# Will this change to a Trainium2 kernel pass its check?

The kernel runs 3 model parts in a row (bertl, olmo1, exaone) on the 8 cores of one Trainium2 chip. It is written with Tile and Bass and kept as a source tree under src/, which a build step joins into one file. The check builds it, runs it in the instruction-level simulator with the race detector on, and compares the outputs with a reference. The source before the change passes.

## The change

~~~diff
--- a/src/bertl/close.py
+++ b/src/bertl/close.py
@@ -1,7 +1,7 @@
 from src.bertl.config import A, B, EPS
 from src.common import rows
-from src.common.base import ALU, P
-from src.common.order import end
+from src.common.base import P
+from src.common.order import after, end
 def run(k, name, chunks):
     nc, t, g = k.nc, k.t, A if name == "A" else B
     ve, pe = k.ve[3], k.pe[3]
@@ -9,21 +9,20 @@
     z, y0, tmp = (t[f"b_{n}{name}"] for n in ("z", "y0", "st"))
     each = 8 // len(chunks)
     with k.section(f"b_close{name}") as ends:
+        rows.add_rows(k, bank, g.width, t[f"b_x1{name}"], t[f"b_bd{name}"])
         blocks = g.width // P
         for b in range(blocks):
             for r in range(8):
                 for q in range(g.parts):
                     c = q * blocks + b
                     src = t[chunks[c // each]][:].rearrange("p r (b c) -> p r b c", c=g.tok)
-                    ins = nc.tensor.matmul(bank[q * g.tok : (q + 1) * g.tok, b * P : (b + 1) * P], src[:, r, c % each, :], t["ident"][:], start=r == 0, stop=r == 7)
+                    ins = nc.tensor.matmul(bank[q * g.tok : (q + 1) * g.tok, b * P : (b + 1) * P], src[:, r, c % each, :], t["ident"][:], start=False, stop=r == 7, skip_group_check=True)
         pe.up(ins)
-        nc.vector.wait_ge(pe.sem, pe.n)
-        ve.up(nc.vector.tensor_tensor(z[:], bank[:, 0 : g.width], z[:], ALU.add))
-        nc.vector.wait_ge(ve.sem, ve.n)
-        mean, rstd = rows.stats(k, z[:], g, tmp[:], sbank, EPS)
-        rows.center(k, y0[:], z[:], mean, rstd)
-        rows.gain(k, y0[:], y0[:], t[f"b_gm{name}"][:], t[f"b_bm{name}"][:])
+        after(nc.vector, pe)
+        rowz = bank[:, 0 : g.width]
+        mean, rstd = rows.stats(k, rowz, g, tmp[:], sbank, EPS)
+        rows.apply(k, y0[:], rowz, mean, rstd, t[f"b_gm{name}"][:], t[f"b_bm{name}"][:], z[:])
         end(ends, ve, z, y0, tmp, bank, sbank, t[f"b_gm{name}"], t[f"b_bm{name}"], t["eps5"])
-        end(ends, pe, *(t[c] for c in chunks), t["ident"], t[g.mean])
+        end(ends, pe, *(t[c] for c in chunks), t["ident"], t[g.mean], t[f"b_x1{name}"], t[f"b_bd{name}"])
         end(ends, k.po[2], t["half"])
 
--- a/src/bertl/out.py
+++ b/src/bertl/out.py
@@ -1,38 +1,32 @@
 from src.bertl.config import EPS, GROUPS
 from src.common import rows
-from src.common.base import ALU
-from src.common.order import end
+from src.common.order import after, end
 BANKS = {"A": (0, 1, 2), "B": (3, 4, 5)}
 def project(k):
     nc, t, made = k.nc, k.t, k.pe[0]
     with k.section("b_project") as ends:
         for name, g in GROUPS:
+            rows.add_rows(k, k.bank[BANKS[name][0]], g.width, t[f"b_xo{name}"], t[f"b_bo{name}"])
+        for name, g in GROUPS:
             col = 0 if name == "A" else 64
             bank = k.bank[BANKS[name][0]]
             for r in range(8):
                 for q in range(g.parts):
-                    ins = nc.tensor.matmul(bank[q * g.tok : (q + 1) * g.tok, 0 : g.width], t["b_got"][:, r, col : col + g.tok], t[f"b_wo{r // 2}"][:, r % 2, q * g.width : (q + 1) * g.width], start=r == 0, stop=r == 7)
+                    ins = nc.tensor.matmul(bank[q * g.tok : (q + 1) * g.tok, 0 : g.width], t["b_got"][:, r, col : col + g.tok], t[f"b_wo{r // 2}"][:, r % 2, q * g.width : (q + 1) * g.width], start=False, stop=r == 7, skip_group_check=True)
             made.up(ins)
-            end(ends, made, bank)
-        end(ends, made, t["b_got"], *(t[f"b_wo{i}"] for i in range(4)))
+            end(ends, made, bank, t[f"b_xo{name}"], t[f"b_bo{name}"])
+        end(ends, made, t["b_got"], t["ident"], *(t[f"b_wo{i}"] for i in range(4)))
 def norm(k, name, g):
     nc, t = k.nc, k.t
     ve, pe = k.ve[3], k.pe[3]
     bank, sbank, fbank = (k.bank[i] for i in BANKS[name])
     z, x1, tmp = (t[f"b_{n}{name}"] for n in ("z", "x1", "st"))
     with k.section(f"b_norm{name}") as ends:
-        ve.up(nc.vector.tensor_tensor(z[:], t[f"b_xo{name}"][:], t[f"b_bo{name}"][:], ALU.add))
-        nc.vector.wait_ge(ve.sem, ve.n)
-        ve.up(nc.vector.tensor_tensor(z[:], bank[:, 0 : g.width], z[:], ALU.add))
-        nc.vector.wait_ge(ve.sem, ve.n)
-        mean, rstd = rows.stats(k, z[:], g, tmp[:], sbank, EPS)
-        rows.center(k, x1[:], z[:], mean, rstd)
-        rows.gain(k, x1[:], x1[:], t[f"b_ga{name}"][:], t[f"b_ba{name}"][:])
+        rowz = bank[:, 0 : g.width]
+        mean, rstd = rows.stats(k, rowz, g, tmp[:], sbank, EPS)
+        rows.apply(k, x1[:], rowz, mean, rstd, t[f"b_ga{name}"][:], t[f"b_ba{name}"][:], z[:])
         rows.flip(k, t[f"b_x1t{name}"][:], x1[:], fbank, g.width)
-        flipped = ve.n
-        ve.up(nc.vector.tensor_tensor(z[:], x1[:], t[f"b_bd{name}"][:], ALU.add))
-        end(ends, ve, t[f"b_x1t{name}"], at=flipped)
-        end(ends, ve, z, x1, tmp, bank, sbank, fbank, *(t[f"b_{n}{name}"] for n in ("xo", "bo", "ga", "ba", "bd")), t["eps5"])
+        end(ends, ve, z, x1, tmp, t[f"b_x1t{name}"], bank, sbank, fbank, t[f"b_ga{name}"], t[f"b_ba{name}"], t["eps5"])
         end(ends, pe, t["ident"], t[g.mean])
         end(ends, k.po[2], t["half"])
 
--- a/src/common/rows.py
+++ b/src/common/rows.py
@@ -1,5 +1,6 @@
 from dataclasses import dataclass
 from src.common.base import ALU
+from src.common.order import after
 @dataclass(frozen=True)
 class Group:
     tok: int
@@ -12,29 +13,31 @@
     nc, t, ve, pe, po = k.nc, k.t, k.ve[3], k.pe[3], k.po[2]
     st, mv, m, r = tmp[:, 0:6], tmp[:, 6:8], tmp[:, 8:10], tmp[:, 10:11]
     ve.up(nc.vector.bn_stats(st, z))
-    nc.vector.wait_ge(ve.sem, ve.n)
+    after(nc.vector, ve)
     ve.up(nc.vector.bn_aggr(mv, st))
-    nc.vector.wait_ge(ve.sem, ve.n)
+    after(nc.vector, ve)
     ve.up(nc.vector.scalar_tensor_tensor(mv[:, 1:2], mv[:, 0:1], mv[:, 0:1], mv[:, 1:2], ALU.mult, ALU.add))
-    nc.tensor.wait_ge(ve.sem, ve.n)
+    after(nc.tensor, ve)
     pe.up(nc.tensor.matmul(bank[:, 0:2], t[g.mean][:], mv, start=True, stop=True))
-    nc.vector.wait_ge(pe.sem, pe.n)
+    after(nc.vector, pe)
     ve.up(nc.vector.tensor_tensor(m, bank[:, 0:2], t[eps][:], ALU.add))
-    nc.vector.wait_ge(ve.sem, ve.n)
+    after(nc.vector, ve)
     ve.up(nc.vector.scalar_tensor_tensor(r, m[:, 0:1], m[:, 0:1], m[:, 1:2], ALU.mult, ALU.subtract, reverse1=True))
-    nc.gpsimd.wait_ge(ve.sem, ve.n)
+    after(nc.gpsimd, ve)
     po.up(nc.gpsimd.tensor_tensor(r, r, t["half"][:], ALU.pow))
-    nc.vector.wait_ge(po.sem, po.n)
     return m[:, 0:1], r
-def center(k, out, z, mean, rstd):
-    ve = k.ve[3]
-    ve.up(k.nc.vector.tensor_scalar(out, z, mean, rstd, ALU.subtract, ALU.mult))
-    k.nc.vector.wait_ge(ve.sem, ve.n)
-def gain(k, out, z, g, b):
-    ve = k.ve[3]
-    ve.up(k.nc.vector.tensor_tensor(out, z, g, ALU.mult))
-    k.nc.vector.wait_ge(ve.sem, ve.n)
-    ve.up(k.nc.vector.tensor_tensor(out, out, b, ALU.add))
+def apply(k, out, z, mean, rstd, gain, bias, scratch):
+    nc, ve = k.nc, k.ve[3]
+    ve.up(nc.vector.scalar_tensor_tensor(scratch, z, mean, gain, ALU.subtract, ALU.mult))
+    after(nc.vector, ve)
+    after(nc.vector, k.po[2])
+    if bias is None:
+        ve.up(nc.vector.tensor_scalar(out, scratch, rstd, None, ALU.mult))
+    else:
+        ve.up(nc.vector.scalar_tensor_tensor(out, scratch, rstd, bias, ALU.mult, ALU.add))
+def add_rows(k, bank, width, *tensors):
+    for i, x in enumerate(tensors):
+        k.nc.tensor.matmul(bank[:, 0:width], k.t["ident"][:], x[:], start=i == 0, stop=False, skip_group_check=True)
 def flip(k, out, src, bank, width):
     nc, t, ve, pe = k.nc, k.t, k.ve[3], k.pe[3]
     n = width // 128
--- a/src/olmo1/enter.py
+++ b/src/olmo1/enter.py
@@ -1,5 +1,6 @@
 from src.common import rows
-from src.common.order import end
+from src.common.base import ALU
+from src.common.order import after, end
 from src.olmo1.config import ENTRY, EPS
 def run(k):
     nc, t = k.nc, k.t
@@ -7,7 +8,8 @@
     y, n0 = t["b_y0A"], t["o_n0"]
     with k.section("o_enter") as ends:
         mean, rstd = rows.stats(k, y[:], ENTRY, t["o_st0"][:], k.bank[2], EPS)
-        rows.center(k, n0[:], y[:], mean, rstd)
+        after(nc.vector, k.po[2])
+        ve.up(nc.vector.tensor_scalar(n0[:], y[:], mean, rstd, ALU.subtract, ALU.mult))
         rows.flip(k, t["o_nt"][:], n0[:], k.bank[5], 512)
         end(ends, ve, y, n0, t["o_nt"], t["o_st0"], k.bank[2], k.bank[5], t["eps6"])
         end(ends, pe, t["ident"], t["mean2"])
--- a/src/olmo1/ffn.py
+++ b/src/olmo1/ffn.py
@@ -1,32 +1,40 @@
 from src.common.base import ACT, ALU, P
-from src.common.order import end
+from src.common.order import after, end
 def gate_up(k, name, lo, hi):
     nc, t = k.nc, k.t
-    gated, upped = k.pe[0], k.pe[1]
+    made = {"g": k.pe[0], "u": k.pe[1]}
     acted, done = k.ac[0], k.ve[0]
     hg, hid, sg = t[f"o_hg{name}"], t["o_hid"], t["o_sg"]
     with k.section(f"o_up{name}{lo}") as ends:
-        for i, j in enumerate(range(lo, hi)):
-            pair = k.bank[2 * (j % 2)], k.bank[2 * (j % 2) + 1]
-            for bank, n, count, free in ((pair[0], "g", gated, acted), (pair[1], "u", upped, done)):
-                if i >= 2:
-                    nc.tensor.wait_ge(free.sem, i - 1)
-                for kt in range(16):
-                    q, b = divmod(kt, 4)
-                    at = b * P + q * 32
-                    ins = nc.tensor.matmul(bank[:, 0:256], t[f"o_w{n}{kt // 2}"][:, kt % 2, j * P : (j + 1) * P], hg[:, :, at : at + 32], start=kt == 0, stop=kt == 15)
-                count.up(ins)
-            nc.scalar.wait_ge(gated.sem, i + 1)
-            if i >= 2:
-                nc.scalar.wait_ge(done.sem, i - 1)
-            acted.up(nc.scalar.activation(sg[:, j % 2, :], pair[0][:, 0:256], ACT.Silu))
-            nc.vector.wait_ge(upped.sem, i + 1)
-            nc.vector.wait_ge(acted.sem, i + 1)
-            done.up(nc.vector.tensor_tensor(hid[:, j, :], pair[1][:, 0:256], sg[:, j % 2, :], ALU.mult))
-        end(ends, upped, hg, *(t[f"o_w{n}{i}"] for n in "gu" for i in range(8)))
-        used = {j % 2 for j in range(lo, hi)}
-        end(ends, acted, *(k.bank[2 * u] for u in used))
-        end(ends, done, hid, sg, *(k.bank[2 * u + 1] for u in used))
+        used = set()
+        for u in range(lo, hi):
+            j, n = u // 2, "gu"[u % 2]
+            bank, free = k.bank[u % 4], (acted, done)[u % 2]
+            if u - 4 >= lo:
+                nc.tensor.wait_ge(free.sem, free.n - 1)
+            for kt in range(16):
+                q, b = divmod(kt, 4)
+                at = b * P + q * 32
+                ins = nc.tensor.matmul(bank[:, 0:256], t[f"o_w{n}{kt // 2}"][:, kt % 2, j * P : (j + 1) * P], hg[:, :, at : at + 32], start=kt == 0, stop=kt == 15)
+            made[n].up(ins)
+            used.add((n, u % 4))
+            if n == "g":
+                after(nc.scalar, made["g"])
+                if u - 3 >= lo:
+                    nc.scalar.wait_ge(done.sem, done.n - 1)
+                acted.up(nc.scalar.activation(sg[:, j % 2, :], bank[:, 0:256], ACT.Silu))
+            else:
+                after(nc.vector, made["u"])
+                if u > lo:
+                    after(nc.vector, acted)
+                done.up(nc.vector.tensor_tensor(hid[:, j, :], bank[:, 0:256], sg[:, j % 2, :], ALU.mult))
+        last = made["gu"[(hi - 1) % 2]]
+        end(ends, last, hg)
+        for n in {n for n, _ in used}:
+            end(ends, made[n], *(t[f"o_w{n}{i}"] for i in range(8)))
+            end(ends, acted if n == "g" else done, sg, *(k.bank[b] for m, b in used if m == n))
+        if done.n:
+            end(ends, done, hid)
 def down(k, name, lo, hi):
     nc, t = k.nc, k.t
     made, by_ve, by_ac = k.pe[2], k.ve[1], k.ac[1]
@@ -49,6 +57,7 @@
                 by_ac.up(nc.scalar.copy(to[:, :, c % 8, :], src))
         end(ends, made, hid, *(t[f"o_wd{j}"] for j in range(8)))
         n = min(hi - lo, 4)
-        end(ends, by_ve, out, *(k.bank[i] for i in range(1, n, 2)))
+        if n > 1:
+            end(ends, by_ve, out, *(k.bank[i] for i in range(1, n, 2)))
         end(ends, by_ac, out, *(k.bank[i] for i in range(0, n, 2)))
 
--- a/src/olmo1/out.py
+++ b/src/olmo1/out.py
@@ -1,33 +1,34 @@
 from src.common import rows
-from src.common.base import ALU
-from src.common.order import end
+from src.common.order import after, end
 from src.olmo1.config import EPS, G
 BANKS = {"A": (0, 1, 2), "B": (3, 4, 7)}
 def project(k):
     nc, t, made = k.nc, k.t, k.pe[0]
     with k.section("o_project") as ends:
+        for name in "AB":
+            rows.add_rows(k, k.bank[BANKS[name][0]], 512, t[f"o_yd{name}"])
         for name, col in (("A", 0), ("B", 32)):
             bank = k.bank[BANKS[name][0]]
             for i in range(16):
                 h, r = divmod(i, 8)
                 for q in range(4):
-                    ins = nc.tensor.matmul(bank[q * 32 : q * 32 + 32, :], t[f"o_got{h}"][:, r, col : col + 32], t[f"o_wo{2 * r + h}"][:, q * 512 : q * 512 + 512], start=i == 0, stop=i == 15)
+                    ins = nc.tensor.matmul(bank[q * 32 : q * 32 + 32, :], t[f"o_got{h}"][:, r, col : col + 32], t[f"o_wo{2 * r + h}"][:, q * 512 : q * 512 + 512], start=False, stop=i == 15, skip_group_check=True)
             made.up(ins)
-            end(ends, made, bank)
-        end(ends, made, t["o_got0"], t["o_got1"], *(t[f"o_wo{i}"] for i in range(16)))
+            end(ends, made, bank, t[f"o_yd{name}"])
+        end(ends, made, t["o_got0"], t["o_got1"], t["ident"], *(t[f"o_wo{i}"] for i in range(16)))
 def norm(k, name):
     nc, t = k.nc, k.t
-    ve, pe = k.ve[3], k.pe[3]
+    ve, pe, kept = k.ve[3], k.pe[3], k.ac[3]
     bank, sbank, fbank = (k.bank[i] for i in BANKS[name])
     x1, h2, tmp = (t[f"o_{n}{name}"] for n in ("x1", "h2", "st"))
     with k.section(f"o_norm{name}") as ends:
-        ve.up(nc.vector.tensor_tensor(x1[:], bank[:], t[f"o_yd{name}"][:], ALU.add))
-        nc.vector.wait_ge(ve.sem, ve.n)
-        mean, rstd = rows.stats(k, x1[:], G, tmp[:], sbank, EPS)
-        rows.center(k, h2[:], x1[:], mean, rstd)
-        ve.up(nc.vector.tensor_tensor(h2[:], h2[:], t["o_gm"][:], ALU.mult))
+        mean, rstd = rows.stats(k, bank[:], G, tmp[:], sbank, EPS)
+        rows.apply(k, h2[:], bank[:], mean, rstd, t["o_gm"][:], None, t["o_u"][:])
+        after(nc.scalar, ve)
+        kept.up(nc.scalar.copy(x1[:], bank[:]))
         rows.flip(k, t[f"o_ht{name}"][:], h2[:], fbank, 512)
-        end(ends, ve, x1, h2, tmp, t[f"o_ht{name}"], bank, sbank, fbank, t[f"o_yd{name}"], t["o_gm"], t["eps6"])
+        end(ends, ve, h2, tmp, t[f"o_ht{name}"], sbank, fbank, t["o_u"], t["o_gm"], t["eps6"])
+        end(ends, kept, x1, bank)
         end(ends, pe, t["ident"], t["mean4"])
         end(ends, k.po[2], t["half"])
 
--- a/src/olmo1/plan.py
+++ b/src/olmo1/plan.py
@@ -22,6 +22,7 @@
     rows += [(f"o_wu{i}", (67 + 4 * i) * KB, (P, 2, 1024), BF, "o_qkv", "o_upB") for i in range(8)]
     rows += [(f"o_wd{j}", (99 + 4 * j) * KB, (P, 2048), BF, "o_ffnA", "o_downB") for j in range(8)]
     rows += [("o_gm", 175 * KB, (P, 512), BF, "o_attend", "o_out"), ("o_hid", 131 * KB, (P, 8, 256), BF, "o_ffnA", "o_downB")]
+    rows += [("o_u", 195 * KB, (P, 512), F32, "o_out", "o_out")]
     rows += [("o_sg", 163 * KB, (P, 2, 256), BF, "o_ffnA", "o_upB")]
     for i, n in enumerate("AB"):
         rows += [
--- a/src/schedule.py
+++ b/src/schedule.py
@@ -28,8 +28,8 @@
     b_loads.second(k)
     o_loads.projections(k)
     b_flip.run(k)
+    b_attend.run(k)
     o_tables.run(k)
-    b_attend.run(k)
     with meeting(k, [t["b_got"]]) as m:
         scatter(m, 0, t["b_got"][:], t["b_mix"][:])
     o_fold.run(k, "q")
@@ -107,51 +107,51 @@
 def group_b(k):
     t = k.t
     e_loads.small(k)
-    o_ffn.gate_up(k, "B", 0, 1)
+    o_ffn.gate_up(k, "B", 0, 2)
     o_close.run(k, "A")
     with meeting(k, [t["e_xg"]], "e") as m:
         e_qkv.enter(k)
         gather(m, 0, t["e_xg"][:], t["e_xs"][:])
-    o_ffn.gate_up(k, "B", 1, 3)
+    o_ffn.gate_up(k, "B", 2, 5)
     e_qkv.run(k)
-    o_ffn.gate_up(k, "B", 3, 4)
+    o_ffn.gate_up(k, "B", 5, 8)
     e_attend.turn(k)
-    o_ffn.gate_up(k, "B", 4, 5)
+    o_ffn.gate_up(k, "B", 8, 9)
     e_attend.scores(k)
     e_loads.tiles(k, "e_wg", "exaone_w_gate")
-    o_ffn.gate_up(k, "B", 5, 6)
+    o_ffn.gate_up(k, "B", 9, 12)
     e_attend.flip(k)
-    o_ffn.gate_up(k, "B", 6, 7)
     e_attend.mix(k)
     e_loads.tiles(k, "e_wu", "exaone_w_up")
-    o_ffn.gate_up(k, "B", 7, 8)
-    e_loads.tiles(k, "e_wd", "exaone_w_down")
+    o_ffn.gate_up(k, "B", 12, 13)
     with meeting(k, [t["e_parts0"]], "e") as m:
         e_out.partial(k, "a", "e_wo", 2, "e_mT")
         gather(m, 0, t["e_parts0"][:], t["e_part"][:])
+    o_ffn.gate_up(k, "B", 13, 16)
+    send_rows(k, "A")
+    e_loads.tiles(k, "e_wd", "exaone_w_down")
+    store_rows(k, "A")
+    e_out.total(k, "a", "e_parts0")
+    o_ffn.down(k, "B", 0, 2)
+    e_out.add_norm(k, "a", 16)
     with meeting(k, [t["o_yg0"]]) as m:
-        o_ffn.down(k, "B", 0, 4)
-        o_ffn.down(k, "B", 4, 8)
+        o_ffn.down(k, "B", 2, 6)
+        e_ffn.run(k)
+        o_ffn.down(k, "B", 6, 8)
         scatter(m, 0, t["o_yg0"][:], t["o_yp0"][:])
-    e_out.total(k, "a", "e_parts0")
-    o_ffn.down(k, "B", 8, 10)
-    e_out.add_norm(k, "a", 16)
-    o_ffn.down(k, "B", 10, 12)
-    e_ffn.run(k)
-    o_ffn.down(k, "B", 12, 14)
     with meeting(k, [t["e_parts1"]], "e") as m:
         e_out.partial(k, "m", "e_wd", 4, "e_hid")
         gather(m, 0, t["e_parts1"][:], t["e_part"][:])
     with meeting(k, [t["o_yg1"]]) as m:
+        o_ffn.down(k, "B", 8, 13)
+        e_out.total(k, "m", "e_parts1")
+        o_ffn.down(k, "B", 13, 14)
+        e_out.add_norm(k, "m", 32)
         o_ffn.down(k, "B", 14, 16)
         scatter(m, 0, t["o_yg1"][:], t["o_yp1"][:])
-    send_rows(k, "A")
-    e_out.total(k, "m", "e_parts1")
-    e_out.add_norm(k, "m", 32)
+    e_close.run(k)
+    k.stores.put(k.outs[2][:, :], t["e_row"][:].rearrange("i h p c -> i (h p c)"))
     o_close.run(k, "B")
     send_rows(k, "B")
-    e_close.run(k)
-    store_rows(k, "A")
-    k.stores.put(k.outs[2][:, :], t["e_row"][:].rearrange("i h p c -> i (h p c)"))
     store_rows(k, "B")
 
~~~

## Review

The change moves residual and bias additions from the vector engine into PSUM accumulation, keeps z only as scratch, adds o_u at 195 KB, counts gate_up in new steps and reorders the schedule. This look asks what src/schedule.py holds in its first part, to see the order of loads, meetings and sections.

~~~text
$ cat -n src/schedule.py | sed -n '1,80p'
1	from src.bertl import attend as b_attend, close as b_close, ffn as b_ffn, flip as b_flip, loads as b_loads, out as b_out
2	from src.bertl import plan as b_plan
3	from src.bertl.config import GROUPS
4	from src.common import consts
5	from src.common.base import BF
6	from src.common.exchange import gather, meeting, scatter
7	from src.common.first import Stores, to_first
8	from src.exaone import attend as e_attend, close as e_close, ffn as e_ffn, keys as e_keys, loads as e_loads, out as e_out
9	from src.exaone import plan as e_plan, qkv as e_qkv
10	from src.olmo1 import attend as o_attend, close as o_close, enter as o_enter, ffn as o_ffn, fold as o_fold, loads as o_loads, out as o_out
11	from src.olmo1 import plan as o_plan, qkv as o_qkv, tables as o_tables
12	LIFE = ["start", "b_flip", "b_qkv", "b_attend", "b_out", "b_up", "b_down", "b_close", "o_enter", "e_keys", "o_qkv", "o_attend", "o_out"]
13	LIFE += ["o_ffnA", "o_closeA", "e_qkv", "e_attend", "e_flip", "e_mix", "o_upB", "e_out", "e_norm", "e_ffn", "o_downB", "o_closeB", "e_close", "end"]
14	def place(k, arena):
15	    for table in (consts.table("start", "end"), b_plan.table(), o_plan.table(), e_plan.table()):
16	        arena.place(table, LIFE)
17	def run(k):
18	    k.stores = Stores(k)
19	    bertl(k)
20	    olmo1(k)
21	    group_b(k)
22	def bertl(k):
23	    t = k.t
24	    b_loads.first(k)
25	    consts.make(k.nc, t)
26	    b_loads.vectors(k)
27	    o_loads.first(k)
28	    b_loads.second(k)
29	    o_loads.projections(k)
30	    b_flip.run(k)
31	    o_tables.run(k)
32	    b_attend.run(k)
33	    with meeting(k, [t["b_got"]]) as m:
34	        scatter(m, 0, t["b_got"][:], t["b_mix"][:])
35	    o_fold.run(k, "q")
36	    b_out.project(k)
37	    with meeting(k, [t["b_xgA"], t["b_xgB"]]) as m:
38	        for i, (n, g) in enumerate(GROUPS):
39	            b_out.norm(k, n, g)
40	            gather(m, i, t[f"b_xg{n}"][:], t[f"b_x1t{n}"][:])
41	    o_fold.run(k, "k")
42	    o_fold.run(k, "v")
43	    o_loads.output(k, 0, 8, gate=k.pe[0])
44	    e_loads.past(k, "k")
45	    b_ffn.up(k, "A")
46	    with meeting(k, [t[f"b_yg{i}"] for i in range(3)]) as m:
47	        for i in range(2):
48	            b_ffn.down(k, "A", 4 * i, 4 * i + 4, t[f"b_yp{i}"])
49	            scatter(m, i, t[f"b_yg{i}"][:], t[f"b_yp{i}"][:])
50	        b_ffn.up(k, "B")
51	        b_ffn.down(k, "B", 0, 8, t["b_yp2"])
52	        scatter(m, 2, t["b_yg2"][:], t["b_yp2"][:])
53	    o_loads.hidden(k, "g", gate=k.pe[3])
54	    b_close.run(k, "A", ["b_yg0", "b_yg1"])
55	    with meeting(k, [t["o_ng"]]) as m:
56	        o_enter.run(k)
57	        gather(m, 0, t["o_ng"][:], t["o_nt"][:])
58	    b_close.run(k, "B", ["b_yg2"])
59	    o_enter.residual(k)
60	    e_keys.run(k)
61	def olmo1(k):
62	    t = k.t
63	    o_loads.output(k, 8, 16, gate=k.pe[0])
64	    o_loads.hidden(k, "u")
65	    o_qkv.run(k)
66	    y0 = {n: k.nc.dram_tensor(f"y0{n}", [8, 128, g.width], BF) for n, g in GROUPS}
67	    with meeting(k, list(y0.values()), "first0") as m:
68	        for i, n in enumerate("AB"):
69	            to_first(k, m, i, y0[n][:, :, :], lambda r: [(y0[n][r, :, :], t[f"b_y0{n}"][:])])
70	    o_loads.gain(k)
71	    o_attend.run(k)
72	    with meeting(k, [t["o_got0"], t["o_got1"]]) as m:
73	        for h in range(2):
74	            scatter(m, h, t[f"o_got{h}"][:], t[f"o_mix{h}"][:])
75	    o_out.project(k)
76	    with meeting(k, [t["o_hgA"], t["o_hgB"]]) as m:
77	        for i, n in enumerate("AB"):
78	            o_out.norm(k, n)
79	            gather(m, i, t[f"o_hg{n}"][:], t[f"o_ht{n}"][:])
80	    o_loads.down(k, gate=k.pe[0])
~~~

The first part showed the LIFE order, the three functions that run calls (bertl, olmo1, group_b) and gates on k.pe[0] and k.pe[3]. This look asks what the rest of src/schedule.py does, above all olmo1 group A and group_b before the change.

~~~text
$ cat -n src/schedule.py | sed -n '80,159p'
80	    o_loads.down(k, gate=k.pe[0])
81	    e_loads.attention(k)
82	    e_loads.past(k, "v")
83	    o_ffn.gate_up(k, "A", 0, 8)
84	    for n, g in GROUPS:
85	        store_y0(k, g, 256 if n == "A" else 0, t[f"b_y0{n}"], y0[n])
86	    with meeting(k, [t["o_yg0"], t["o_yg1"]]) as m:
87	        for c in range(2):
88	            o_ffn.down(k, "A", 8 * c, 8 * c + 8)
89	            scatter(m, c, t[f"o_yg{c}"][:], t[f"o_yp{c}"][:])
90	def store_y0(k, g, at, own, others):
91	    for q in range(g.parts):
92	        part, col = slice(q * g.tok, (q + 1) * g.tok), slice(q * g.width, (q + 1) * g.width)
93	        k.stores.put(k.outs[0][at : at + g.tok, col], own[part, :])
94	        rest = k.outs[0][at + g.tok : at + 8 * g.tok, col].rearrange("(r i) c -> r i c", i=g.tok)
95	        k.stores.put(rest, others[1:8, part, :])
96	def send_rows(k, n):
97	    t = k.t
98	    with meeting(k, [t[f"o_all{n}"]], "first" + n) as m:
99	        to_first(k, m, 0, t[f"o_all{n}"][:], lambda r: [(t[f"o_all{n}"][:, r, :], t[f"o_y1{n}"][:])])
100	def store_rows(k, n):
101	    t = k.t
102	    for q in range(4):
103	        part = slice(32 * q, 32 * q + 32)
104	        dst = k.outs[1][:, q * 512 : q * 512 + 512].rearrange("(r n i) c -> n i r c", n=2, i=32)["AB".index(n)]
105	        k.stores.put(dst[:, 0, :], t[f"o_y1{n}"][part, :])
106	        k.stores.put(dst[:, 1:8, :], t[f"o_all{n}"][part, 1:8, :])
107	def group_b(k):
108	    t = k.t
109	    e_loads.small(k)
110	    o_ffn.gate_up(k, "B", 0, 1)
111	    o_close.run(k, "A")
112	    with meeting(k, [t["e_xg"]], "e") as m:
113	        e_qkv.enter(k)
114	        gather(m, 0, t["e_xg"][:], t["e_xs"][:])
115	    o_ffn.gate_up(k, "B", 1, 3)
116	    e_qkv.run(k)
117	    o_ffn.gate_up(k, "B", 3, 4)
118	    e_attend.turn(k)
119	    o_ffn.gate_up(k, "B", 4, 5)
120	    e_attend.scores(k)
121	    e_loads.tiles(k, "e_wg", "exaone_w_gate")
122	    o_ffn.gate_up(k, "B", 5, 6)
123	    e_attend.flip(k)
124	    o_ffn.gate_up(k, "B", 6, 7)
125	    e_attend.mix(k)
126	    e_loads.tiles(k, "e_wu", "exaone_w_up")
127	    o_ffn.gate_up(k, "B", 7, 8)
128	    e_loads.tiles(k, "e_wd", "exaone_w_down")
129	    with meeting(k, [t["e_parts0"]], "e") as m:
130	        e_out.partial(k, "a", "e_wo", 2, "e_mT")
131	        gather(m, 0, t["e_parts0"][:], t["e_part"][:])
132	    with meeting(k, [t["o_yg0"]]) as m:
133	        o_ffn.down(k, "B", 0, 4)
134	        o_ffn.down(k, "B", 4, 8)
135	        scatter(m, 0, t["o_yg0"][:], t["o_yp0"][:])
136	    e_out.total(k, "a", "e_parts0")
137	    o_ffn.down(k, "B", 8, 10)
138	    e_out.add_norm(k, "a", 16)
139	    o_ffn.down(k, "B", 10, 12)
140	    e_ffn.run(k)
141	    o_ffn.down(k, "B", 12, 14)
142	    with meeting(k, [t["e_parts1"]], "e") as m:
143	        e_out.partial(k, "m", "e_wd", 4, "e_hid")
144	        gather(m, 0, t["e_parts1"][:], t["e_part"][:])
145	    with meeting(k, [t["o_yg1"]]) as m:
146	        o_ffn.down(k, "B", 14, 16)
147	        scatter(m, 0, t["o_yg1"][:], t["o_yp1"][:])
148	    send_rows(k, "A")
149	    e_out.total(k, "m", "e_parts1")
150	    e_out.add_norm(k, "m", 32)
151	    o_close.run(k, "B")
152	    send_rows(k, "B")
153	    e_close.run(k)
154	    store_rows(k, "A")
155	    k.stores.put(k.outs[2][:, :], t["e_row"][:].rearrange("i h p c -> i (h p c)"))
156	    store_rows(k, "B")
~~~

Line 83 of src/schedule.py lies outside the hunks and still calls gate_up for A with 0 and 8, while the changed loop halves its index with u // 2. This look asks what gate_up and down read and write before the change.

~~~text
$ cat -n src/olmo1/ffn.py | sed -n '1,53p'
1	from src.common.base import ACT, ALU, P
2	from src.common.order import end
3	def gate_up(k, name, lo, hi):
4	    nc, t = k.nc, k.t
5	    gated, upped = k.pe[0], k.pe[1]
6	    acted, done = k.ac[0], k.ve[0]
7	    hg, hid, sg = t[f"o_hg{name}"], t["o_hid"], t["o_sg"]
8	    with k.section(f"o_up{name}{lo}") as ends:
9	        for i, j in enumerate(range(lo, hi)):
10	            pair = k.bank[2 * (j % 2)], k.bank[2 * (j % 2) + 1]
11	            for bank, n, count, free in ((pair[0], "g", gated, acted), (pair[1], "u", upped, done)):
12	                if i >= 2:
13	                    nc.tensor.wait_ge(free.sem, i - 1)
14	                for kt in range(16):
15	                    q, b = divmod(kt, 4)
16	                    at = b * P + q * 32
17	                    ins = nc.tensor.matmul(bank[:, 0:256], t[f"o_w{n}{kt // 2}"][:, kt % 2, j * P : (j + 1) * P], hg[:, :, at : at + 32], start=kt == 0, stop=kt == 15)
18	                count.up(ins)
19	            nc.scalar.wait_ge(gated.sem, i + 1)
20	            if i >= 2:
21	                nc.scalar.wait_ge(done.sem, i - 1)
22	            acted.up(nc.scalar.activation(sg[:, j % 2, :], pair[0][:, 0:256], ACT.Silu))
23	            nc.vector.wait_ge(upped.sem, i + 1)
24	            nc.vector.wait_ge(acted.sem, i + 1)
25	            done.up(nc.vector.tensor_tensor(hid[:, j, :], pair[1][:, 0:256], sg[:, j % 2, :], ALU.mult))
26	        end(ends, upped, hg, *(t[f"o_w{n}{i}"] for n in "gu" for i in range(8)))
27	        used = {j % 2 for j in range(lo, hi)}
28	        end(ends, acted, *(k.bank[2 * u] for u in used))
29	        end(ends, done, hid, sg, *(k.bank[2 * u + 1] for u in used))
30	def down(k, name, lo, hi):
31	    nc, t = k.nc, k.t
32	    made, by_ve, by_ac = k.pe[2], k.ve[1], k.ac[1]
33	    hid, out = t["o_hid"], t[f"o_yp{lo // 8}"]
34	    to = out[:].rearrange("p s (b c) -> p s b c", c=32)
35	    with k.section(f"o_down{name}{lo}") as ends:
36	        for i, c in enumerate(range(lo, hi)):
37	            bank = k.bank[i % 4]
38	            if i >= 4:
39	                nc.tensor.wait_ge(*((by_ve if i % 2 else by_ac).sem, (i - 4) // 2 + 1))
40	            for j in range(8):
41	                ins = nc.tensor.matmul(bank[:, 0:256], t[f"o_wd{j}"][:, c * P : (c + 1) * P], hid[:, j, :], start=j == 0, stop=j == 7)
42	            made.up(ins)
43	            src = bank[:, 0:256].rearrange("p (s c) -> p s c", s=8)
44	            if i % 2:
45	                nc.vector.wait_ge(made.sem, i + 1)
46	                by_ve.up(nc.vector.tensor_copy(to[:, :, c % 8, :], src))
47	            else:
48	                nc.scalar.wait_ge(made.sem, i + 1)
49	                by_ac.up(nc.scalar.copy(to[:, :, c % 8, :], src))
50	        end(ends, made, hid, *(t[f"o_wd{j}"] for j in range(8)))
51	        n = min(hi - lo, 4)
52	        end(ends, by_ve, out, *(k.bank[i] for i in range(1, n, 2)))
53	        end(ends, by_ac, out, *(k.bank[i] for i in range(0, n, 2)))
~~~

The diff showed only a part of src/olmo1/plan.py. This look asks where o_hid, o_u, o_sg and their neighbours lie in memory and between which stages they live.

~~~text
$ cat -n src/olmo1/plan.py | sed -n '1,39p'
1	from src.common.arena import KB
2	from src.common.base import BF, F32, P
3	def wo_life(i):
4	    return "b_qkv" if i < 3 else "b_out" if i < 12 else "b_up"
5	def table():
6	    rows = [(f"o_raw{n}", at * KB, (P, 16, 256), BF, "start", "b_up") for n, at in zip("qkv", (19, 27, 85))]
7	    rows += [("o_wf", 163 * KB, (P, 8, 768), BF, "b_out", "o_qkv"), ("o_fold", 175 * KB, (P, 4, 256), F32, "b_out", "b_up")]
8	    rows += [(f"o_cs{i}", (179 + i) * KB, (P, 4, P), BF, "start", "b_flip") for i in range(2)]
9	    rows += [("vecs", 181 * KB, (48, P), BF, "start", "b_flip"), ("cols", 205 * KB + 512, (P, 48), F32, "b_flip", "end")]
10	    rows += [("o_cst", 193 * KB, (P, 2, 512), BF, "b_flip", "o_qkv")]
11	    rows += [("o_n0", 96 * KB, (P, 512), BF, "b_close", "o_enter"), ("o_nt", 97 * KB, (P, 512), BF, "b_close", "o_enter")]
12	    rows += [("o_ng", 175 * KB, (P, 8, 512), BF, "o_enter", "o_qkv")]
13	    rows += [("o_rope", 183 * KB, (P, 4, 512), BF, "o_qkv", "o_qkv")]
14	    rows += [(f"o_{n}{h}", (187 + 2 * h + i) * KB, (P, 512), BF, "o_qkv", "o_attend") for h in range(2) for i, n in enumerate("qk")]
15	    rows += [("o_v", 191 * KB, (P, 4, 256), BF, "o_qkv", "o_attend")]
16	    rows += [("o_p", 183 * KB, (P, 4, 512), BF, "o_attend", "o_attend"), ("o_pT", 195 * KB, (P, 3, 512), BF, "o_attend", "o_attend")]
17	    rows += [(f"o_mix{h}", (198 + h) * KB, (P, 8, 64), BF, "o_attend", "o_out") for h in range(2)]
18	    rows += [(f"o_got{h}", (200 + h) * KB, (P, 8, 64), BF, "o_attend", "o_out") for h in range(2)]
19	    rows += [("o_sm", 205 * KB + 704, (P, 4, 4), F32, "o_attend", "o_attend"), ("o_st0", 205 * KB + 768, (P, 12), F32, "b_close", "o_enter")]
20	    rows += [(f"o_wo{i}", (99 + 4 * i) * KB, (P, 2048), BF, wo_life(i), "o_out") for i in range(16)]
21	    rows += [(f"o_wg{i}", (35 + 4 * i) * KB, (P, 2, 1024), BF, "b_close", "o_upB") for i in range(8)]
22	    rows += [(f"o_wu{i}", (67 + 4 * i) * KB, (P, 2, 1024), BF, "o_qkv", "o_upB") for i in range(8)]
23	    rows += [(f"o_wd{j}", (99 + 4 * j) * KB, (P, 2048), BF, "o_ffnA", "o_downB") for j in range(8)]
24	    rows += [("o_gm", 175 * KB, (P, 512), BF, "o_attend", "o_out"), ("o_hid", 131 * KB, (P, 8, 256), BF, "o_ffnA", "o_downB")]
25	    rows += [("o_sg", 163 * KB, (P, 2, 256), BF, "o_ffnA", "o_upB")]
26	    for i, n in enumerate("AB"):
27	        rows += [
28	            (f"o_yd{n}", (202 + i) * KB, (P, 512), BF, "o_enter", "o_out"),
29	            (f"o_x1{n}", (167 + 2 * i) * KB, (P, 512), F32, "o_out", "o_close" + n),
30	            (f"o_h2{n}", (171 + i) * KB, (P, 512), BF, "o_out", "o_out"),
31	            (f"o_ht{n}", (173 + i) * KB, (P, 512), BF, "o_out", "o_ffnA"),
32	            (f"o_hg{n}", (176 + 8 * i) * KB, (P, 8, 512), BF, "o_out", "o_ffnA" if n == "A" else "o_upB"),
33	            (f"o_st{n}", 205 * KB + 832 + 64 * i, (P, 12), F32, "o_out", "o_out"),
34	            (f"o_all{n}", (51 + 8 * i) * KB, (P, 8, 512), BF, "e_out", "end"),
35	            (f"o_y1{n}", (164 + i) * KB, (P, 512), BF, "o_close" + n, "end"),
36	        ]
37	    for i in range(2):
38	        rows += [(f"o_yp{i}", (135 + 4 * i) * KB, (P, 8, 256), BF, "o_ffnA", "o_closeB"), (f"o_yg{i}", (143 + 4 * i) * KB, (P, 8, 256), BF, "o_ffnA", "o_closeB")]
39	    return rows
~~~

src/olmo1/plan.py imports from src/common/arena.py, not yet read. This look asks how a tile is placed at a given offset and what happens when two tiles share bytes.

~~~text
$ cat -n src/common/arena.py | sed -n '1,23p'
1	from src.common.base import BF, F32, P
2	KB = 1024
3	SIZE = 206 * KB
4	class Arena:
5	    def __init__(self, k, stack):
6	        self.k, nc = k, k.nc
7	        stack.enter_context(nc.sbuf_tensor("arena", [P, SIZE // 4], F32))
8	        self.base, self.placed = nc.sbuf_base - SIZE, []
9	        k.bank = [nc.alloc_psum_tensor(f"bank{i}", [P, 512], F32) for i in range(8)]
10	    def place(self, table, life):
11	        for name, at, shape, dtype, first, last in table:
12	            size = (2 if dtype == BF else 4) * _product(shape[1:])
13	            a, b = life.index(first), life.index(last)
14	            assert at % 32 == 0 and at + size <= SIZE and a <= b, name
15	            for other, lo, hi, c, d in self.placed:
16	                assert at >= hi or at + size <= lo or a > d or b < c, f"{name} meets {other}"
17	            self.placed.append((name, at, at + size, a, b))
18	            self.k.t[name] = self.k.nc.alloc_sbuf_tensor_at(name, list(shape), dtype, offset=self.base + at)
19	def _product(shape):
20	    n = 1
21	    for s in shape:
22	        n *= s
23	    return n
~~~

The printed lines place tiles at fixed offsets with an assert against overlap by LIFE, and o_hid spans stages o_ffnA to o_downB over bytes of o_wo8. This look asks where b_x1, b_bd, b_xo, b_bo and b_z lie, until when, and in which dtype.

~~~text
$ cat -n src/bertl/plan.py | sed -n '1,35p'
1	from src.bertl.config import GROUPS, ROWS
2	from src.common.arena import KB
3	from src.common.base import BF, F32, P
4	def table():
5	    rows = [(f"b_x{i}", (99 + 2 * i) * KB, (P, 1024), BF, "start", "b_flip") for i in range(6)]
6	    rows += [(f"b_xt{b}", (111 + 6 * b) * KB, (P, 8, 384), BF, "b_flip", "b_attend") for b in range(2)]
7	    rows += [(f"b_w{n}", (123 + 2 * i) * KB, (P, 8, P), BF, "start", "b_attend") for i, n in enumerate("qkv")]
8	    for b in range(2):
9	        rows += [(f"b_{n}t{b}", 129 * KB + 768 * (2 * i + b), (P, 384), BF, "b_qkv", "b_attend") for i, n in enumerate("qk")]
10	        rows += [(f"b_v{b}", 132 * KB + 768 * b, (P, 3, P), BF, "b_qkv", "b_attend")]
11	        rows += [(f"b_pT{b}", 136 * KB + 512 + 4608 * b, (P, 2, 3, 384), BF, "b_attend", "b_attend")]
12	    rows += [("b_p", 133 * KB + 512, (P, 4, 384), BF, "b_attend", "b_attend"), ("b_sm", 145 * KB + 512, (P, 4, 4), F32, "b_attend", "b_attend")]
13	    rows += [(f"b_wo{i}", (147 + 4 * i) * KB, (P, 2, 1024), BF, "start", "b_out") for i in range(4)]
14	    for i, (n, _) in enumerate(ROWS):
15	        rows += [(f"b_{n}A", (183 + i) * KB, (P, 512), BF, "start", "b_close"), (f"b_{n}B", 189 * KB + 512 * i, (P, 256), BF, "start", "b_close")]
16	    rows += [(f"b_b{n}", 192 * KB + 32 * i, (P, 4 if n == "up" else 1), F32, "start", "b_down") for i, n in enumerate(("q", "k", "up"))]
17	    rows += [("b_bv", 192 * KB + 256, (P, P), BF, "start", "b_attend")]
18	    rows += [("b_mix", 199 * KB + 512, (P, 8, 96), BF, "b_attend", "b_out"), ("b_got", 201 * KB, (P, 8, 96), BF, "b_attend", "b_out")]
19	    rows += [("b_wup", 35 * KB, (P, 8, 512), BF, "start", "b_down"), ("b_wdn", 43 * KB, (P, 4, 1024), BF, "start", "b_down")]
20	    for n, g in GROUPS:
21	        a = n == "A"
22	        size = g.width * 2
23	        rows += [
24	            (f"b_z{n}", (195 if a else 197) * KB, (P, g.width), F32, "b_out", "b_close"),
25	            (f"b_xo{n}", (198 if a else 199) * KB, (P, g.width), BF, "start", "b_out"),
26	            (f"b_xg{n}", (51 if a else 59) * KB, (P, 8, g.width), BF, "b_out", "b_down"),
27	            (f"b_hid{n}", (63 if a else 67) * KB, (P, 4, 8 * g.tok), BF, "b_up", "b_down"),
28	            (f"b_x1{n}", 93 * KB + (0 if a else 1024), (P, g.width), BF, "b_out", "b_close"),
29	            (f"b_x1t{n}", 94 * KB + (512 if a else 1536), (P, g.width), BF, "b_out", "b_up"),
30	            (f"b_st{n}", 98 * KB + (0 if a else 64), (P, 12), F32, "b_out", "b_close"),
31	            (f"b_y0{n}", 204 * KB + (0 if a else 1024), (P, g.width), BF, "b_close", "o_out"),
32	        ]
33	    rows += [(f"b_yp{i}", (69 + 4 * i) * KB, (P, 8, 256), BF, "b_down", "b_close") for i in range(3)]
34	    rows += [(f"b_yg{i}", (81 + 4 * i) * KB, (P, 8, 256), BF, "b_down", "b_close") for i in range(3)]
35	    return rows
~~~

The printed lines did not show the other tables placed at 195 KB or at stages after o_out. This look asks where the exaone tiles lie and in which stages they live.

~~~text
$ cat -n src/exaone/plan.py | sed -n '1,24p'
1	from src.common.arena import KB
2	from src.common.base import BF, F32, P
3	def table():
4	    rows = [(f"e_kp{i}", (19 + 4 * i) * KB, (P, 4, 8, 64), BF, "b_down", "e_keys") for i in range(4)]
5	    rows += [(f"e_kT{i}", (3 + 4 * i) * KB, (P, 4, 512), BF, "e_keys", "e_attend") for i in range(4)]
6	    rows += [(f"e_vp{i}", (19 + 4 * i) * KB, (P, 4, 8, 64), BF, "o_qkv", "e_mix") for i in range(4)]
7	    rows += [("e_w", 151 * KB, (P, 16, 384), BF, "o_ffnA", "e_qkv"), ("e_wo", 192 * KB, (P, 2, 2048), BF, "o_ffnA", "e_out")]
8	    rows += [("e_wg", 3 * KB, (P, 16, 512), BF, "e_flip", "e_ffn"), ("e_wu", 19 * KB, (P, 16, 512), BF, "o_upB", "e_ffn")]
9	    rows += [("e_wd", 35 * KB, (P, 4, 2048), BF, "e_out", "e_close"), ("e_row", 67 * KB, (16, 2, P, 8), BF, "e_close", "e_close")]
10	    rows += [("e_xs", 166 * KB, (P, 256), BF, "o_closeA", "e_qkv"), ("e_xg", 176 * KB, (P, 8, 256), BF, "o_closeA", "e_qkv")]
11	    rows += [("e_gqk", 171 * KB, (16, 5, 64), BF, "o_closeA", "e_qkv"), ("e_cs", 171 * KB + 640, (16, 2, 32), BF, "o_closeA", "e_qkv")]
12	    rows += [("e_q", 180 * KB, (16, 5, 64), F32, "e_qkv", "e_qkv"), ("e_sq", 181 * KB + 256, (16, 5, 64), F32, "e_qkv", "e_qkv")]
13	    rows += [("e_qd", 182 * KB + 512, (16, 5, 2, 64), BF, "e_qkv", "e_attend"), ("e_rs", 166 * KB + 512, (16, 8), F32, "e_qkv", "e_qkv")]
14	    rows += [("e_vn", 166 * KB + 544, (16, 64), BF, "e_qkv", "e_mix"), ("e_qT", 205 * KB, (P, 5, 16), BF, "e_attend", "e_attend")]
15	    rows += [("e_qb", 200 * KB, (P, 16, 16, 4), BF, "e_attend", "e_attend"), ("e_p", 202 * KB, (64, 2, 4, P), BF, "e_attend", "e_flip")]
16	    rows += [("e_pT", 204 * KB, (P, 8, 64), BF, "e_flip", "e_mix"), ("e_sm", 166 * KB + 672, (64, 8), F32, "e_attend", "e_attend")]
17	    rows += [("e_pnm", 166 * KB + 704, (64, 16), BF, "e_attend", "e_flip"), ("e_pn", 166 * KB + 736, (16, 64), BF, "e_flip", "e_mix")]
18	    rows += [("e_mT", 166 * KB + 864, (P, 2, 16), BF, "e_mix", "e_out")]
19	    rows += [("e_x1", 172 * KB, (P, 256), F32, "e_qkv", "e_close"), ("e_x1h", 173 * KB, (P, 256), BF, "e_norm", "e_close")]
20	    rows += [("e_part", 173 * KB + 512, (P, 256), BF, "e_out", "e_close"), ("e_sq2", 174 * KB, (P, 256), F32, "e_out", "e_close")]
21	    rows += [("e_t", 175 * KB, (P, 256), F32, "e_out", "e_close"), ("e_ss", 205 * KB + 160, (P, 2, 16), F32, "e_out", "e_close")]
22	    rows += [("e_parts0", 176 * KB, (P, 8, 256), BF, "e_out", "e_norm"), ("e_parts1", 180 * KB, (P, 8, 256), BF, "e_ffn", "e_close")]
23	    rows += [("e_sg", 171 * KB + 768, (P, 4, 16), BF, "e_ffn", "e_ffn"), ("e_hid", 171 * KB + 896, (P, 4, 16), BF, "e_ffn", "e_ffn")]
24	    return rows
~~~

The reads of src so far did not show how the library treats a read of memory that nobody has written. This look asks which files and lines of lib/concourse mention unwritten or uninitialized memory.

~~~text
$ grep -rnE 'uninit|unwritten|never written|not been written|stale|poison' lib/concourse
(library or docs, not printed)
~~~

The call at line 83 passes A, 0 and 8, and the changed loop counts half steps. This look asks whether gate_up has other callers or wrappers in src that could alter its bounds.

~~~text
$ grep -rnE 'gate_up|o_hid\b|"o_ffnA"' src
src/olmo1/plan.py:23:    rows += [(f"o_wd{j}", (99 + 4 * j) * KB, (P, 2048), BF, "o_ffnA", "o_downB") for j in range(8)]
src/olmo1/plan.py:24:    rows += [("o_gm", 175 * KB, (P, 512), BF, "o_attend", "o_out"), ("o_hid", 131 * KB, (P, 8, 256), BF, "o_ffnA", "o_downB")]
src/olmo1/plan.py:25:    rows += [("o_sg", 163 * KB, (P, 2, 256), BF, "o_ffnA", "o_upB")]
src/olmo1/plan.py:31:            (f"o_ht{n}", (173 + i) * KB, (P, 512), BF, "o_out", "o_ffnA"),
src/olmo1/plan.py:32:            (f"o_hg{n}", (176 + 8 * i) * KB, (P, 8, 512), BF, "o_out", "o_ffnA" if n == "A" else "o_upB"),
src/olmo1/plan.py:38:        rows += [(f"o_yp{i}", (135 + 4 * i) * KB, (P, 8, 256), BF, "o_ffnA", "o_closeB"), (f"o_yg{i}", (143 + 4 * i) * KB, (P, 8, 256), BF, "o_ffnA", "o_closeB")]
src/olmo1/ffn.py:3:def gate_up(k, name, lo, hi):
src/olmo1/ffn.py:7:    hg, hid, sg = t[f"o_hg{name}"], t["o_hid"], t["o_sg"]
src/olmo1/ffn.py:33:    hid, out = t["o_hid"], t[f"o_yp{lo // 8}"]
src/schedule.py:13:LIFE += ["o_ffnA", "o_closeA", "e_qkv", "e_attend", "e_flip", "e_mix", "o_upB", "e_out", "e_norm", "e_ffn", "o_downB", "o_closeB", "e_close", "end"]
src/schedule.py:83:    o_ffn.gate_up(k, "A", 0, 8)
src/schedule.py:110:    o_ffn.gate_up(k, "B", 0, 1)
src/schedule.py:115:    o_ffn.gate_up(k, "B", 1, 3)
src/schedule.py:117:    o_ffn.gate_up(k, "B", 3, 4)
src/schedule.py:119:    o_ffn.gate_up(k, "B", 4, 5)
src/schedule.py:122:    o_ffn.gate_up(k, "B", 5, 6)
src/schedule.py:124:    o_ffn.gate_up(k, "B", 6, 7)
src/schedule.py:127:    o_ffn.gate_up(k, "B", 7, 8)
src/exaone/plan.py:7:    rows += [("e_w", 151 * KB, (P, 16, 384), BF, "o_ffnA", "e_qkv"), ("e_wo", 192 * KB, (P, 2, 2048), BF, "o_ffnA", "e_out")]
~~~

The tables show b_x1 and b_bd live to b_close, b_z and o_u stages do not cross at 195 KB, and e_wo starts at o_ffnA; line 83 is the caller for A that the grep of src listed, with bounds 0 and 8. The grep of lib/concourse pointed to a flag for uninitialized reads at line 176 of timeline_sim.py. This look asks where that flag is consulted and what a reader of overlapping tensors at fixed offsets meets.

~~~text
$ grep -rnE 'check_uninit|[Uu]ninitiali[sz]ed (read|mem|SBUF)|bytes (of|from) (another|a dead|an older)|no longer (holds|owns)|owned by another|overwritten by' lib/concourse
(library or docs, not printed)
~~~

The earlier grep pointed to bass_interp_rust.pyi lines 453 and 465 for the uninitialized-read check. This look asks what the lines around them say about which reads are refused.

~~~text
$ cat -n lib/concourse/bass_interp_rust.pyi | sed -n '425,490p'
(library or docs, not printed)
~~~

The stub lines after bass_interp_rust.pyi line 461 showed that, by default, a read of bytes that are unwritten or last written through another tensor raises. The table in src/olmo1/plan.py shows o_wo8 and o_hid both starting at 131 KB. This look asks in src/olmo1/loads.py what o_loads.output writes into the o_wo tiles, to see who last wrote bytes 133 to 135 KB.

~~~text
$ cat -n src/olmo1/loads.py | sed -n '1,23p'
1	from src.common.base import P
2	from src.common.stream import spread
3	from src.olmo1.config import G
4	def first(k):
5	    t, I = k.t, k.ins
6	    for i, n in enumerate(("cos", "sin")):
7	        src = I[f"olmo1_{n}"][:, :].rearrange("(t p) e -> p t e", p=P)
8	        k.stream.feed("o_cs", [(t[f"o_cs{i}"], [(t[f"o_cs{i}"][:, :, h * 64 : h * 64 + 64], src) for h in range(2)])])
9	    vecs = [(t["vecs"][16 * i : 16 * i + 16, :], I[n][:].rearrange("(k p) -> k p", p=P)) for i, n in enumerate(("olmo1_g_a", "exaone_g_a2", "exaone_g_m2"))]
10	    k.stream.feed("vecs", [(t["vecs"], vecs)])
11	def projections(k):
12	    k.stream.feed("o_raw", [(k.t[f"o_raw{n}"], [(k.t[f"o_raw{n}"][:], k.ins[f"olmo1_w_{n}"][:, :].rearrange("(k p) c -> p k c", p=P))]) for n in "qkv"])
13	def output(k, lo, hi, gate=None):
14	    wo = k.ins["olmo1_w_o"]
15	    k.stream.feed(f"o_wo{lo}", [(k.t[f"o_wo{i}"], [(k.t[f"o_wo{i}"][:], wo[i * P : (i + 1) * P, :])]) for i in range(lo, hi)], gate=gate)
16	def hidden(k, n, gate=None):
17	    src = k.ins["olmo1_w_gate" if n == "g" else "olmo1_w_up"]
18	    k.stream.feed(f"o_w{n}", [(k.t[f"o_w{n}{i}"], [(k.t[f"o_w{n}{i}"][:], src[i * 256 : (i + 1) * 256, :].rearrange("(k p) c -> p k c", p=P))]) for i in range(8)], gate=gate)
19	def gain(k):
20	    k.stream.feed("o_gm", [(k.t["o_gm"], spread(k.t["o_gm"], k.ins["olmo1_g_m"], G))])
21	def down(k, gate=None):
22	    wd = k.ins["olmo1_w_down"]
23	    k.stream.feed("o_wd", [(k.t[f"o_wd{j}"], [(k.t[f"o_wd{j}"][:], wd[j * P : (j + 1) * P, :])]) for j in range(8)], gate=gate)
~~~

The lines of src/olmo1/loads.py showed that a DMA fills o_wo8. Still open: the bodies of e_ffn, o_close and b_attend, and the sends of rows for A. Does the check confirm that down for A reads the unfilled half of o_hid?

## Verdict

1. The change makes gate_up count half steps: j = u // 2, even u for gate, odd u for up. The calls for B now run from 0 to 16. The call for A, src/schedule.py line 83, is outside the hunks and keeps 0, 8.
2. Before, range(0, 8) in src/olmo1/ffn.py line 9 wrote hid[:, 0] to hid[:, 7]. Now u = 0..7 gives j = 0..3, so hid[:, 4:8] is unwritten when down for A starts.
3. down, line 41, still multiplies hid[:, j] for j = 0..7. No wait helps: the producer is missing.
4. o_hid is 8 x 256 x 2 bytes = 4 KB from 131 KB (src/olmo1/plan.py line 24), so its upper half is 133 to 135 KB. o_wo8 starts at 99 + 4 x 8 = 131 KB, also 4 KB, and its DMA (src/olmo1/loads.py line 15) wrote those bytes.
5. bass_interp_rust.pyi lines 461 to 463: a read of unwritten bytes, or bytes last written through another tensor, raises by default.
6. Closed: b_x1 and b_bd live to b_close (src/bertl/plan.py lines 15 and 28); o_u at 195 to 197 KB meets no tile of o_out in the three tables read; the scalar copy of bank waits for ve.
7. Open, weighed lower: the new order in group_b, later than this read, and the unread body of b_attend. The verdict is bad read, at the first down for A.

Forecast: bad read.

## The check

~~~text
tile_stack_bertl_olmo1_exaone.py: 38 modules, 1486 lines
E   concourse.bass_interp.WorkerFailure: Worker process crashed during simulation: 1 (exit code 1), 2 (exit code 1), 3 (exit code 1), 4 (exit code 1), 5 (exit code 1), 6 (exit code 1), 7 (exit code 1), 8 (exit code 1)
E   Worker 1 raised RuntimeError: Attempt to read data for sbuf tensor timed_kernel/o_hid_240 (id: 153) accessed memory that's potentially conflicting with
E     - timed_kernel/o_wo8_207 (debug: Some(OpDebugInfo(OpDebugInfoData { op_name: None, tensorizer_id: None, filename: Some("tile_stack_bertl_olmo1_exaone.py"), lineno: Some(32), bass_funcname: Some("common_arena__Arena.place"), kernel_name: Some("test_tile_stack_bertl_olmo1_exaone:timed_kernel"), 
E    [len(self.mem_ids) = 220]
E   caused by RuntimeError: in instruction I-2838: OpDebugInfo(OpDebugInfoData { op_name: None, tensorizer_id: None, filename: Some("tile_stack_bertl_olmo1_exaone.py"), lineno: Some(1085), bass_funcname: Some("olmo1_ffn__down"), kernel_name: Some("test_tile_stack_bertl_olmo1_exaone:timed_kernel"), 
E   (The other workers' errors are in this exception's `raised`, and on stderr.)
1 failed
~~~

## Finding the cause

The check confirmed it: worker 1 raised on a read of o_hid against bytes of o_wo8, in olmo1_ffn__down. This look asks whether the calls of gate_up in the changed src still give A the bounds 0 and 8, and which bounds the calls for B have.

~~~text
$ grep -rnE 'o_ffn\.(gate_up|down)\(' src
src/schedule.py:83:    o_ffn.gate_up(k, "A", 0, 8)
src/schedule.py:88:            o_ffn.down(k, "A", 8 * c, 8 * c + 8)
src/schedule.py:110:    o_ffn.gate_up(k, "B", 0, 2)
src/schedule.py:115:    o_ffn.gate_up(k, "B", 2, 5)
src/schedule.py:117:    o_ffn.gate_up(k, "B", 5, 8)
src/schedule.py:119:    o_ffn.gate_up(k, "B", 8, 9)
src/schedule.py:122:    o_ffn.gate_up(k, "B", 9, 12)
src/schedule.py:126:    o_ffn.gate_up(k, "B", 12, 13)
src/schedule.py:130:    o_ffn.gate_up(k, "B", 13, 16)
src/schedule.py:135:    o_ffn.down(k, "B", 0, 2)
src/schedule.py:138:        o_ffn.down(k, "B", 2, 6)
src/schedule.py:140:        o_ffn.down(k, "B", 6, 8)
src/schedule.py:146:        o_ffn.down(k, "B", 8, 13)
src/schedule.py:148:        o_ffn.down(k, "B", 13, 14)
src/schedule.py:150:        o_ffn.down(k, "B", 14, 16)
~~~

The message named a conflict between o_hid and o_wo8 in worker 1. This look asks which instruction and which tensors check.log names for the other workers.

~~~text
$ grep -rnE 'potentially conflicting|accessed memory|in instruction I-|RaceCondition|SemaphoreRace' check.log
18:RuntimeError: in instruction I-2838: OpDebugInfo(OpDebugInfoData { op_name: None, tensorizer_id: None, filename: Some("tile_stack_bertl_olmo1_exaone.py"), lineno: Some(1085), bass_funcname: Some("olmo1_ffn__down"), kernel_name: Some("test_tile_stack_bertl_olmo1_exaone:timed_kernel"
34:RuntimeError: Attempt to read data for sbuf tensor timed_kernel/o_hid_240 (id: 153) accessed memory that's potentially conflicting with
38:RuntimeError: in instruction I-2838: OpDebugInfo(OpDebugInfoData { op_name: None, tensorizer_id: None, filename: Some("tile_stack_bertl_olmo1_exaone.py"), lineno: Some(1085), bass_funcname: Some("olmo1_ffn__down"), kernel_name: Some("test_tile_stack_bertl_olmo1_exaone:timed_kernel"
54:RuntimeError: Attempt to read data for sbuf tensor timed_kernel/o_hid_240 (id: 153) accessed memory that's potentially conflicting with
58:RuntimeError: in instruction I-2838: OpDebugInfo(OpDebugInfoData { op_name: None, tensorizer_id: None, filename: Some("tile_stack_bertl_olmo1_exaone.py"), lineno: Some(1085), bass_funcname: Some("olmo1_ffn__down"), kernel_name: Some("test_tile_stack_bertl_olmo1_exaone:timed_kernel"
74:RuntimeError: Attempt to read data for sbuf tensor timed_kernel/o_hid_240 (id: 153) accessed memory that's potentially conflicting with
78:RuntimeError: in instruction I-2838: OpDebugInfo(OpDebugInfoData { op_name: None, tensorizer_id: None, filename: Some("tile_stack_bertl_olmo1_exaone.py"), lineno: Some(1085), bass_funcname: Some("olmo1_ffn__down"), kernel_name: Some("test_tile_stack_bertl_olmo1_exaone:timed_kernel"
94:RuntimeError: Attempt to read data for sbuf tensor timed_kernel/o_hid_240 (id: 153) accessed memory that's potentially conflicting with
98:RuntimeError: in instruction I-2838: OpDebugInfo(OpDebugInfoData { op_name: None, tensorizer_id: None, filename: Some("tile_stack_bertl_olmo1_exaone.py"), lineno: Some(1085), bass_funcname: Some("olmo1_ffn__down"), kernel_name: Some("test_tile_stack_bertl_olmo1_exaone:timed_kernel"
114:RuntimeError: Attempt to read data for sbuf tensor timed_kernel/o_hid_240 (id: 153) accessed memory that's potentially conflicting with
118:RuntimeError: in instruction I-2838: OpDebugInfo(OpDebugInfoData { op_name: None, tensorizer_id: None, filename: Some("tile_stack_bertl_olmo1_exaone.py"), lineno: Some(1085), bass_funcname: Some("olmo1_ffn__down"), kernel_name: Some("test_tile_stack_bertl_olmo1_exaone:timed_kernel
134:RuntimeError: Attempt to read data for sbuf tensor timed_kernel/o_hid_240 (id: 153) accessed memory that's potentially conflicting with
[cut]
~~~

The grep showed that line 83 alone among the seven B calls and one A call keeps old units, and check.log names the same instruction I-2838 and o_hid for each printed error. Does giving A the full 16 half steps fill o_hid before down for A reads it?

The message names a read of o_hid in olmo1_ffn__down that met bytes last written through o_wo8. The changed loop in src/olmo1/ffn.py takes j = u // 2, so one block j needs two steps. The calls for B in src/schedule.py were rewritten to cover 0 to 16, while line 83 still passes 0 and 8 for A. Steps 0 to 7 write hid[:, 0] to hid[:, 3]. The down section for A, at line 88, multiplies hid[:, 0] to hid[:, 7]; the upper 2 KB of o_hid, from 133 KB, still hold the weights that the DMA put into o_wo8, which starts at 131 KB. The line that set it off is j, n = u // 2 in gate_up, together with the call at line 83 that was not rewritten.

~~~diff
--- a/src/schedule.py
+++ b/src/schedule.py
@@ -80,7 +80,7 @@
     o_loads.down(k, gate=k.pe[0])
     e_loads.attention(k)
     e_loads.past(k, "v")
-    o_ffn.gate_up(k, "A", 0, 8)
+    o_ffn.gate_up(k, "A", 0, 16)
     for n, g in GROUPS:
         store_y0(k, g, 256 if n == "A" else 0, t[f"b_y0{n}"], y0[n])
     with meeting(k, [t["o_yg0"], t["o_yg1"]]) as m:
~~~

With 16 steps for A, gate_up writes hid[:, 0] to hid[:, 7], and the read of o_hid in the first down section should no longer meet bytes of o_wo8. The kernel likely passes; the new order in group_b remains the less certain part.

~~~text
tile_stack_bertl_olmo1_exaone.py: 38 modules, 1486 lines
Relative error of output 0 in the simulator: 3.488e-03
Relative error of output 1 in the simulator: 6.119e-03
Relative error of output 2 in the simulator: 9.056e-03
1 passed
~~~

## Why

In src/olmo1/ffn.py the changed gate_up takes j = u // 2, so a block of o_hid needs two steps, gate and up. The calls for B in src/schedule.py were rewritten to run from 0 to 16, but line 83 still passed 0 and 8 for A. Steps 0 to 7 therefore wrote hid[:, 0] to hid[:, 3], while down multiplies hid[:, 0] to hid[:, 7]. The unwritten half lies on bytes of o_wo8, which, like o_hid, starts at 131 KB. The failed run named o_hid against o_wo8 in olmo1_ffn__down; changing only the 8 on line 83 to 16 made the check pass.

In the two versions that passed, the bounds given for A covered all eight blocks of o_hid that down reads; in the one that failed they covered four.

Read before the verdict: src/schedule.py:1-80, src/schedule.py:80-159, src/olmo1/ffn.py:1-53, src/olmo1/plan.py:1-39, src/common/arena.py:1-23, src/bertl/plan.py:1-35, src/exaone/plan.py:1-24, lib/concourse/bass_interp_rust.pyi:425-490, src/olmo1/loads.py:1-23.
